# Will this change to a Trainium2 kernel pass its check?

The kernel runs 3 model parts in a row (tinystar, lstm, stablelm) on the 8 cores of one Trainium2 chip. It is written with Tile and Bass and kept as a source tree under src/, which a build step joins into one file. The check builds it, runs it in the instruction-level simulator with the race detector on, and compares the outputs with a reference. The source before the change passes.

## The change

~~~diff
--- a/src/loads.py
+++ b/src/loads.py
@@ -15,9 +15,9 @@
         Gate("kv0"), o0, *up0[:2], *keys[0:2], *up0[2:], down0[0], keys[2], down0[1], kv1, keys[3], down0[2], keys[4],
         down0[3], q1, keys[5], o1, keys[6], *up1[:2],
         Gate("kv1"), *keys[7:9], *up1[2:], *keys[9:11], *down1[:2], keys[11], down1[2], *keys[12:16], down1[3],
-        w_in, w_back, lstm_o, so, sq,
-        Gate("xt"), sk,
-        Gate("state0"), sv,
-        Gate("state1"), *values,
+        w_in, w_back, lstm_o,
+        Gate("xt"), sq,
+        Gate("state0"), sk,
+        Gate("state1"), sv, so, *values,
     ]
 
--- a/src/lstm/state.py
+++ b/src/lstm/state.py
@@ -4,10 +4,10 @@
 def load_state(core, ins):
     arena, nc = core.arena, core.nc
     h0 = arena.tile("h0", [SEQS, WIDTH], BF16, name="h0")
-    nc.sync.dma_start(out=h0[:], in_=ins["lstm_h0"][:, :].rearrange("(j c) n -> c j n", c=8))
+    nc.gpsimd.dma_start(out=h0[:], in_=ins["lstm_h0"][:, :].rearrange("(j c) n -> c j n", c=8))
     c0 = arena.tile("c0", [SEQS, P], BF16, name="c0")
     mine = ins["lstm_c0"][:, :].rearrange("(j c) (b u) -> b c j u", c=8, u=P)[bass.ds(core.pid, 1)].squeeze(0)
-    nc.sync.dma_start(out=c0[:], in_=mine)
+    nc.gpsimd.dma_start(out=c0[:], in_=mine)
     return h0, c0
 def turn_state(core, h0, c0):
     arena, nc, eye = core.arena, core.nc, core.consts.eye
--- a/src/schedule.py
+++ b/src/schedule.py
@@ -28,9 +28,9 @@
         core.consts.load("step", "spread", "split")
         late = []
         def load_rest():
-            core.stable_gains = Columns(core, "stable_gains", 8, stablelm_weights.column_vectors(ins), core.nc.sync)
+            core.stable_gains = Columns(core, "stable_gains", 8, stablelm_weights.column_vectors(ins), core.nc.gpsimd)
             rows = lstm_weights.row_vectors(ins, core.pid) + stablelm_weights.row_vectors(ins)
-            core.rows_late = Rows(core, "rows_late", rows, core.nc.sync)
+            core.rows_late = Rows(core, "rows_late", rows, core.nc.gpsimd)
             late.extend([lstm_state.load_state(core, ins), stablelm_weights.load_angles(core, ins)])
         keys = Keys(core, "turn_keys")
         x, (xt, handover_exchange) = tinystar.run(core, x, load_rest, keys.turn_groups)
@@ -43,9 +43,10 @@
         sent = []
         def between(t, rows):
             if t == 2:
-                sent.append(handover.send_output(core, y0))
                 core.spare.add(stablelm.task(core, keys, angles, rows[0], rows[1], outs[2]))
             core.spare.fill(BUDGET[t])
+            if t == 2:
+                sent.append(handover.send_output(core, y0))
             if t == 4:
                 handover.store_output(core, sent[0], outs[0])
         lstm.run(core, loaded, xt, outs[1], between)
--- a/src/stablelm/weights.py
+++ b/src/stablelm/weights.py
@@ -15,7 +15,7 @@
 def load_angles(core, ins):
     raw = core.arena.tile("angles", [P, 2, ROTARY], BF16, name="angles_raw")
     for i, name in enumerate(("cos", "sin")):
-        core.nc.sync.dma_start(out=raw[:, i, :], in_=ins[f"stablelm_{name}"][:, :].to_broadcast([P, ROTARY]))
+        core.nc.gpsimd.dma_start(out=raw[:, i, :], in_=ins[f"stablelm_{name}"][:, :].to_broadcast([P, ROTARY]))
     return raw
 def cast_angles(core, raw):
     out = core.arena.tile("angles_cast", [P, 2, ROTARY], F32, name="angles")
--- a/src/tinystar/handover.py
+++ b/src/tinystar/handover.py
@@ -27,10 +27,10 @@
     marks = exchange.send(parts, "R p f -> S p R f")
     core.stream.open("xt", marks[1])
 def send_output(core, y0):
-    rows = core.arena.tile("outputs", [P, 8, WIDTH], BF16, name="y0_all")
-    send_to_first(core, rows[:], lambda rank: rows[:, rank, :], y0[:])
+    rows = core.nc.dram_tensor("y0_first", [8 * P, WIDTH], BF16)
+    slots = rows[:, :].rearrange("(m c) d -> c m d", c=8)
+    send_to_first(core, rows[:, :], lambda rank: slots[rank], y0[:])
     return rows
 def store_output(core, rows, out):
-    target = out[:, :].rearrange("(m c) d -> m (c d)", c=8)
-    store_on_first(core, core.nc.sync, target, rows[:].rearrange("m c d -> m (c d)"))
+    store_on_first(core, core.nc.sync, out[:, :], rows[:, :])
 
~~~

## Review

The change moves loads between queues, reorders gated weight loads and sends y0 to a DRAM tensor. What does src/schedule.py show of the order in which load_rest, tinystar.run and between are called?

~~~text
$ cat -n src/schedule.py | sed -n '1,70p'
1	from contextlib import ExitStack
2	from src.common.core import Core
3	from src.common.stream import Stream
4	from src.common.vectors import Columns, Rows
5	from src.loads import bulk
6	from src.lstm import layer as lstm
7	from src.lstm import state as lstm_state
8	from src.lstm import weights as lstm_weights
9	from src.stablelm import layer as stablelm
10	from src.stablelm import weights as stablelm_weights
11	from src.stablelm.cache import Keys
12	from src.tinystar import handover
13	from src.tinystar import layer as tinystar
14	from src.tinystar import weights as tinystar_weights
15	BUDGET = (2.3, 1.2, 5, 6, 6, 6, 6, 6)
16	def run(tc, ins, outs):
17	    with ExitStack() as stack:
18	        core = Core(stack, tc)
19	        stack.enter_context(tc.manual_schedule())
20	        x = tinystar.load_tokens(core, ins)
21	        core.stream = Stream(core, bulk(core, ins))
22	        core.stream.start("q0")
23	        core.load_consts()
24	        core.consts.load("eye")
25	        core.gains = Columns(core, "gains", 6, tinystar_weights.column_vectors(ins), core.nc.scalar)
26	        core.consts.cast("eye")
27	        core.rows = Rows(core, "rows", tinystar_weights.row_vectors(ins), core.nc.scalar)
28	        core.consts.load("step", "spread", "split")
29	        late = []
30	        def load_rest():
31	            core.stable_gains = Columns(core, "stable_gains", 8, stablelm_weights.column_vectors(ins), core.nc.sync)
32	            rows = lstm_weights.row_vectors(ins, core.pid) + stablelm_weights.row_vectors(ins)
33	            core.rows_late = Rows(core, "rows_late", rows, core.nc.sync)
34	            late.extend([lstm_state.load_state(core, ins), stablelm_weights.load_angles(core, ins)])
35	        keys = Keys(core, "turn_keys")
36	        x, (xt, handover_exchange) = tinystar.run(core, x, load_rest, keys.turn_groups)
37	        loaded, angles = late
38	        y0 = handover.round_output(core, x)
39	        handover.send_input(core, y0, handover_exchange)
40	        keys.role = "late"
41	        keys.turn_groups(1)
42	        core.spare.add(keys.task())
43	        sent = []
44	        def between(t, rows):
45	            if t == 2:
46	                sent.append(handover.send_output(core, y0))
47	                core.spare.add(stablelm.task(core, keys, angles, rows[0], rows[1], outs[2]))
48	            core.spare.fill(BUDGET[t])
49	            if t == 4:
50	                handover.store_output(core, sent[0], outs[0])
51	        lstm.run(core, loaded, xt, outs[1], between)
52	        core.spare.finish()
~~~

The hook order in src/schedule.py is known from lines 44 to 50, with send_output at t == 2 and store_output at t == 4; the helpers that these two call are not shown there. Which files of src/ define or use send_to_first, store_on_first and dram_tensor?

~~~text
$ grep -rnE 'send_to_first|store_on_first|dram_tensor|class Exchange|y0_all|"outputs"' src
src/tinystar/handover.py:1:from src.common.exchange import Gather, send_to_first, store_on_first
src/tinystar/handover.py:30:    rows = core.arena.tile("outputs", [P, 8, WIDTH], BF16, name="y0_all")
src/tinystar/handover.py:31:    send_to_first(core, rows[:], lambda rank: rows[:, rank, :], y0[:])
src/tinystar/handover.py:35:    store_on_first(core, core.nc.sync, target, rows[:].rearrange("m c d -> m (c d)"))
src/common/plan.py:58:    ("outputs", 12288),
src/common/exchange.py:30:def send_to_first(core, out, slot, mine):
src/common/exchange.py:41:def store_on_first(core, engine, out, source):
src/lstm/output.py:2:from src.common.exchange import Gather, send_to_first, store_on_first
src/lstm/output.py:40:    rows = core.nc.dram_tensor(f"y1_from{first}", [SEQS * n, 8 * P], BF16)
src/lstm/output.py:42:    send_to_first(core, rows[:, :], lambda rank: slots[rank], mine)
src/lstm/output.py:43:    store_on_first(core, core.nc.sync, out[SEQS * first : SEQS * (first + n), :], rows[:, :])
src/stablelm/output.py:2:from src.common.exchange import Gather, send_to_first, store_on_first
src/stablelm/output.py:21:    send_to_first(core, rows[:], lambda rank: rows[:, rank, :], mine[:])
src/stablelm/output.py:22:    store_on_first(core, nc.sync, out[:, :], rows[:].rearrange("b r f -> b (r f)"))
~~~

The grep showed the helpers defined at src/common/exchange.py lines 30 and 41, and src/lstm/output.py already making a DRAM tensor at line 40 and sending into it at line 42. What does src/common/exchange.py do for semaphores, waits and engines in send_to_first and store_on_first?

~~~text
$ cat -n src/common/exchange.py | sed -n '1,70p'
1	from concourse import mybir
2	from concourse.libnrt import ArmIdentity, PhysicalAddress, logical_to_physical_core_id
3	from concourse.replica_groups import get_dma_mask_from_physical
4	from src.common.types import CORES, GROUP
5	class Gather:
6	    def __init__(self, core, outs, stream=None):
7	        self.outs = outs
8	        self.manager = core.tc.collective(replica_groups=GROUP, shared_outs=outs, sems=len(outs), stream=stream)
9	        self.collective = self.manager.__enter__()
10	    def send(self, parts, pattern, sizes=None):
11	        cc, sent = self.collective, []
12	        for recv, out, mine in zip(cc.sems, self.outs, parts):
13	            inc = cc.remote_dma_broadcast_einops(out, mine, remote_sem=recv, repeat=pattern, sizes=sizes)
14	            sent.append((recv, inc, out))
15	        marks = [cc.wait_inc(recv, inc, acquire=[out]) for recv, inc, out in sent]
16	        self.manager.__exit__(None, None, None)
17	        return marks
18	def route_to_first(arm):
19	    rank = arm.logical % CORES
20	    phys = logical_to_physical_core_id(arm.logical - rank, arm.node_id_4)
21	    first = PhysicalAddress.from_phys(phys, arm.node_id_4)
22	    return rank, first.pnc, first.rid, get_dma_mask_from_physical(arm.pa.phys, first.phys)
23	def arriving_on_first():
24	    sums = {}
25	    for k in range(128):
26	        rank, _, _, mask = route_to_first(arm := ArmIdentity(k, n=128))
27	        sums.setdefault(arm.logical - rank, []).append(bin(mask).count("1"))
28	    (total,) = {sum(counts) for counts in sums.values()}
29	    return total
30	def send_to_first(core, out, slot, mine):
31	    tc, ties_none = core.tc, dict(stream="first", alternate_barrier_sems=True)
32	    with tc.collective(replica_groups=GROUP, shared_outs=[out], sems=2, **ties_none) as cc:
33	        recv, sent = cc.sems
34	        for arm in tc.SwitchCoreId([mybir.EngineType.Pool], n=128):
35	            rank, pid, routing_id, mask = route_to_first(arm)
36	            route = dict(pid=pid, routing_id=routing_id, dma_engine_mask=mask)
37	            cc.remote_dma(slot(rank), mine, remote_sem=recv, local_sem=sent, **route)
38	            cc.wait_inc(sent, bin(mask).count("1"), acquire_for_writing=[mine])
39	            if rank == 0:
40	                cc.wait_inc(recv, arriving_on_first(), acquire=[out])
41	def store_on_first(core, engine, out, source):
42	    engine.dma_start(out=out, in_=source, cond=core.pid < 1)
~~~

src/common/exchange.py lines 30 to 42 showed a collective on stream first with alternating barrier semaphores, remote sends and wait_inc calls inside an arm switch on Pool, and a conditional store on the passed engine. Which lines of src/ name the other collectives, streams and the Pool engine's users?

~~~text
$ grep -rnE 'Gather\(|collective|stream=|gpsimd|Pool|send_to_first\(|\.send\(' src
src/tinystar/handover.py:16:    return tiles, Gather(core, [t[:].rearrange("p r k m -> p r (k m)") for t in tiles])
src/tinystar/handover.py:27:    marks = exchange.send(parts, "R p f -> S p R f")
src/tinystar/handover.py:31:    send_to_first(core, rows[:], lambda rank: rows[:, rank, :], y0[:])
src/tinystar/layer.py:19:    nc.gpsimd.memset(qt[HEAD:P, :], 0.0)
src/tinystar/layer.py:21:        nc.gpsimd.memset(kt[v][HEAD:P, :, :], 0.0)
src/tinystar/layer.py:22:    nc.gpsimd.memset(kt[1][HEAD : HEAD + 3, :, :], 1.0)
src/tinystar/layer.py:23:    nc.gpsimd.memset(core.vo[:, :, HEAD : HEAD + 1], 1.0)
src/tinystar/layer.py:30:        exchange = Gather(core, [every[:]])
src/tinystar/project.py:27:    (mark,) = exchange.send([mine[:]], "R (j m) f -> S (R m) j f", sizes={"m": 16})
src/tinystar/attend.py:23:        nc.gpsimd.tensor_copy(self.kt2[0:HEAD, :, :], self.kt1[0:HEAD, :, :])
src/tinystar/attend.py:24:        nc.gpsimd.tensor_copy(self.vo[:, :, 0:HEAD], every[:, :, HEAD : 2 * HEAD])
src/common/norm.py:12:    nc.gpsimd.tensor_scalar(rstd[:], moments[:, 1:2], eps, None, ALU.add)
src/common/norm.py:13:    nc.gpsimd.tensor_tensor(rstd[:], rstd[:], core.half[:], ALU.pow)
src/common/core.py:14:        self.nc.gpsimd.memset(self.half[:], -0.5)
src/common/consts.py:19:        nc.gpsimd.memset(self.ones[:], 1.0)
src/common/consts.py:25:                nc.gpsimd.memset(out[:], 0.0)
src/common/exchange.py:6:    def __init__(self, core, outs, stream=None):
src/common/exchange.py:8:        self.manager = core.tc.collective(replica_groups=GROUP, shared_outs=outs, sems=len(outs), stream=stream)
src/common/exchange.py:9:        self.collective = self.manager.__enter__()
src/common/exchange.py:11:        cc, sent = self.collective, []
src/common/exchange.py:30:def send_to_first(core, out, slot, mine):
src/common/exchange.py:31:    tc, ties_none = core.tc, dict(stream="first", alternate_barrier_sems=True)
src/common/exchange.py:32:    with tc.collective(replica_groups=GROUP, shared_outs=[out], sems=2, **ties_none) as cc:
src/common/exchange.py:34:        for arm in tc.SwitchCoreId([mybir.EngineType.Pool], n=128):
src/lstm/step.py:50:        self.exchange = Gather(core, [self.tile[:]], "state")
src/lstm/step.py:52:        (mark,) = self.exchange.send([mine[:]], "R p f -> S p R f")
src/lstm/output.py:30:    exchange = Gather(core, [rows[:]], "rows")
src/lstm/output.py:33:    (mark,) = exchange.send([mine[:]], "R (c j) u -> S (j c) R u", sizes={"c": 8})
src/lstm/output.py:42:    send_to_first(core, rows[:, :], lambda rank: slots[rank], mine)
src/stablelm/output.py:13:    exchange = Gather(core, [every[:].rearrange("p r i b -> p r (i b)")], "rows")
src/stablelm/output.py:14:    exchange.send([mix[:].rearrange("p i b -> p (i b)")], "R p f -> S p R f")
src/stablelm/output.py:21:    send_to_first(core, rows[:], lambda rank: rows[:, rank, :], mine[:])
src/stablelm/project.py:7:    core.nc.gpsimd.tensor_copy(x[0:96, :], first[:].rearrange("s r u -> s (r u)"))
src/stablelm/project.py:65:    nc.gpsimd.memset(out[:], 0.0)
src/stablelm/attend.py:43:    core.nc.gpsimd.memset(out[:], 0.0)
~~~

The grep for the helpers placed the arena plan in src/common/plan.py, where outputs has 12288 bytes at line 58. Which regions of the arena lie over each other there, and where do the weights of stablelm lie?

~~~text
$ cat -n src/common/plan.py | sed -n '1,80p'
1	SBUF_BYTES = 192 * 1024
2	BANK_BYTES = 2048
3	SLOT = 9216
4	SLOTS = 8
5	SPOTS = {}
6	def _lay(first, table, limit=SBUF_BYTES):
7	    for name, size in table:
8	        assert name not in SPOTS and first % 32 == 0, name
9	        SPOTS[name] = (first, size)
10	        first += size
11	    assert first <= limit, f"{table[-1][0]} ends at {first}, {first - limit} bytes too far"
12	    return first
13	def _share(name, owner):
14	    SPOTS[name] = SPOTS[owner]
15	_ring = _lay(0, [
16	    ("fixed", 32),
17	    ("consts", 2688),
18	    ("gains", 384),
19	    ("stable_gains", 128),
20	    ("angles", 32),
21	    ("rows_late", 2816),
22	    ("small", 1024),
23	    ("state", 3072),
24	    ("cell", 768),
25	    ("state_mine", 384),
26	    ("stable_gains_rows", 2048),
27	    ("h0", 2048),
28	    ("c0", 256),
29	])
30	_keys = _lay(_ring, [("ring", SLOT * SLOTS)])
31	_work = _lay(_keys, [("keys", 65536)])
32	_lay(_work, [
33	    ("kt", 4096),
34	    ("vo", 2048),
35	    ("qt", 3072),
36	    ("x", 3072),
37	    ("xn", 1536),
38	    ("h", 1536),
39	    ("kv_all", 2048),
40	    ("pt", 3072),
41	    ("mix", 1536),
42	    ("mixed", 768),
43	    ("hid", 6144),
44	    ("rows", 9728),
45	    ("wkv", 1536),
46	])
47	_share("const_raw", "hid")
48	_share("kv", "mixed")
49	_share("x_first", "mix")
50	_share("gains_rows", "x")
51	_share("y0t", "hid")
52	_late = _lay(_work, [
53	    ("xt", 9216),
54	    ("x_mine", 1536),
55	    ("step", 3456),
56	    ("y1_mine", 2048),
57	    ("y1", 4096),
58	    ("outputs", 12288),
59	    ("sx", 2048),
60	    ("query_blocks", 2048),
61	    ("v_new", 512),
62	    ("scores", 2048),
63	    ("top", 256),
64	    ("spread_max", 512),
65	])
66	_share("y0", "sx")
67	_share("x_raw", "query_blocks")
68	_share("y2_mine", "v_new")
69	_share("smix", "spread_max")
70	LATE_WEIGHTS = {"sk": 0, "sv": 8192, "w_in": 36864, "w_back": 45056, "lstm_o": 53248, "so": 55296, "sq": 63488}
71	_gap = _ring + 16384
72	_lay(_gap, [
73	    ("sxn", 2048),
74	    ("sh", 4096),
75	    ("qk", 2048),
76	    ("turning", 1024),
77	    ("product", 1024),
78	    ("sq", 512),
79	    ("angles_cast", 64),
80	], _gap + 20480)
~~~

src/common/plan.py line 66 places y0 on the bytes of sx, and the grep of Pool's users showed a gpsimd copy in src/stablelm/project.py at line 7. What does src/stablelm/project.py show of when the tile in sx is made and written?

~~~text
$ cat -n src/stablelm/project.py | sed -n '1,75p'
1	from src.common.matmul import accumulate
2	from src.common.norm import normalize
3	from src.common.types import ACT, ALU, BF16, F32, P, X
4	from src.stablelm.config import BLOCKS, EPS, HEAD, HEADS, MINE, ROTARY, SEQS, UNIQUE
5	def take_rows(core, first, second):
6	    x = core.arena.tile("sx", [P, UNIQUE], BF16, name="sx")
7	    core.nc.gpsimd.tensor_copy(x[0:96, :], first[:].rearrange("s r u -> s (r u)"))
8	    core.nc.vector.tensor_copy(x[96:P, :], second[0:32, :, :].rearrange("s r u -> s (r u)"))
9	    return x
10	def normed(core, x):
11	    arena, nc = core.arena, core.nc
12	    xn = arena.tile("sxn", [P, UNIQUE], BF16, name="sxn")
13	    normalize(core, xn[:], x[:], UNIQUE, EPS, "s", chunk=512)
14	    h = arena.tile("sh", [P, 2, BLOCKS, SEQS], BF16, name="sh")
15	    view = xn[:].rearrange("t (p k) -> t k p", k=BLOCKS)
16	    banks = [arena.bank("late", [P, BLOCKS // 2, SEQS], BF16, turn=j, name=f"sh_bank{j}") for j in range(2)]
17	    for k in range(BLOCKS):
18	        nc.tensor.transpose(banks[k // 4][:, k % 4, :], view[:, k, :], core.consts.eye[:])
19	    for k in range(BLOCKS // 2):
20	        for a in range(2):
21	            for j in (k, k + 4):
22	                source, out = banks[j // 4][:, j % 4, :], h[:, a, j, :]
23	                gain, bias = core.stable_gains.at("g", a, j), core.stable_gains.at("b", a, j)
24	                if j < 4:
25	                    nc.vector.tensor_scalar(out, source, gain, bias, ALU.mult, ALU.add)
26	                else:
27	                    nc.scalar.activation(out, source, ACT.Identity, bias=bias, scale=gain)
28	    return h
29	def queries_keys_values(core, h):
30	    bank = core.arena.bank("qkv", [P, 3, MINE], F32, name="sqkv_bank")
31	    ones = core.consts.ones[0:1, 0:SEQS]
32	    for i, name in enumerate(("q", "k", "v")):
33	        w = core.stream.get(f"s{name}")
34	        pairs = [(h[:, a, k, :], w[:, BLOCKS * a + k, :]) for a in range(2) for k in range(BLOCKS)]
35	        accumulate(core.nc, bank[:, i, :], pairs + [(ones, core.rows_late.at(f"s_b_{name}", 0, MINE))])
36	        yield 2.1
37	    return bank
38	def rotated(core, bank, angles):
39	    arena, nc = core.arena, core.nc
40	    qk = arena.tile("qk", [P, 2 * HEADS, HEAD], F32, name="qk")
41	    source = bank[:, 0:2, :].rearrange("b i (h e) -> b (i h) e", e=HEAD)
42	    nc.scalar.copy(qk[:, :, 2 * ROTARY :], source[:, :, 2 * ROTARY :])
43	    shape = [P, 2 * HEADS, ROTARY]
44	    cos, sin = (angles[:, i, :].unsqueeze(1).to_broadcast(shape) for i in range(2))
45	    lo, hi = source[:, :, 0:ROTARY], source[:, :, ROTARY : 2 * ROTARY]
46	    part = lambda i: arena.tile("turning", shape, F32, at=256 * i, name=f"turning{i}")
47	    a, b, c, d = (part(i) for i in range(4))
48	    nc.vector.tensor_tensor(a[:], lo, cos, ALU.mult)
49	    nc.vector.tensor_tensor(b[:], hi, sin, ALU.mult)
50	    nc.vector.tensor_tensor(c[:], hi, cos, ALU.mult)
51	    nc.vector.tensor_tensor(d[:], lo, sin, ALU.mult)
52	    nc.vector.tensor_tensor(qk[:, :, 0:ROTARY], a[:], b[:], ALU.subtract)
53	    nc.vector.tensor_tensor(qk[:, :, ROTARY : 2 * ROTARY], c[:], d[:], ALU.add)
54	    return qk
55	def new_scores(core, qk):
56	    arena, nc = core.arena, core.nc
57	    product = arena.tile("product", [P, HEADS, HEAD], F32, name="product")
58	    nc.vector.tensor_tensor(product[:], qk[:, 0:HEADS, :], qk[:, HEADS:, :], ALU.mult)
59	    out = arena.tile("small", [P, HEADS], F32, at=384, name="new_scores")
60	    nc.vector.tensor_reduce(out[:], product[:], X, ALU.add)
61	    return out
62	def turned_queries(core, qk):
63	    arena, nc = core.arena, core.nc
64	    out = arena.tile("query_blocks", [P, SEQS, 2, 2, 2], BF16, name="query_blocks")
65	    nc.gpsimd.memset(out[:], 0.0)
66	    q = arena.tile("sq", [P, MINE], BF16, name="sq")
67	    nc.vector.tensor_copy(q[:].rearrange("b (h e) -> b h e", e=HEAD), qk[:, 0:HEADS, :])
68	    bank = arena.bank("odd", [P, 2, SEQS], BF16, name="sq_bank")
69	    for i in range(2):
70	        nc.tensor.transpose(bank[:, i, :], q[:, i * P : (i + 1) * P], core.consts.eye[:])
71	    for half in range(2):
72	        for par in range(2):
73	            target = out[half * HEAD : (half + 1) * HEAD, :, half, :, par].rearrange("e b i -> e i b")
74	            source = bank[par * HEAD : (par + 1) * HEAD, :, :]
75	            (nc.vector.tensor_copy if par else nc.scalar.copy)(target, source)
~~~

The plan lines 66 and 70 gave y0 shared with sx and fixed offsets for the late weights. Where in src/ are the spare queue, its fill method and the order of its tasks defined?

~~~text
$ grep -rnE 'class Spare|def fill|def add|def finish|yield|spare|def task' src
src/tinystar/residual.py:5:def add_projected(core, x, lhs, rhs, n, bias, tag):
src/tinystar/residual.py:15:def feed_forward(core, i, x, h, spare, times):
src/tinystar/residual.py:25:            spare()
src/schedule.py:42:        core.spare.add(keys.task())
src/schedule.py:47:                core.spare.add(stablelm.task(core, keys, angles, rows[0], rows[1], outs[2]))
src/schedule.py:48:            core.spare.fill(BUDGET[t])
src/schedule.py:52:        core.spare.finish()
src/common/core.py:10:        self.spare = Background()
src/common/tasks.py:4:    def add(self, task):
src/common/tasks.py:6:    def fill(self, budget):
src/common/tasks.py:13:    def finish(self, task=None):
src/stablelm/layer.py:6:def task(core, keys, angles, first, second, out):
src/stablelm/layer.py:10:    yield 5.0
src/stablelm/layer.py:11:    bank = yield from project.queries_keys_values(core, h)
src/stablelm/layer.py:18:    yield 4.0
src/stablelm/layer.py:19:    s = yield from attend.scores(core, keys, queries)
src/stablelm/layer.py:24:    yield 6.0
src/stablelm/layer.py:25:    mix = yield from attend.mixed(core, weights, diagonal, v_new)
src/stablelm/project.py:36:        yield 2.1
src/stablelm/cache.py:28:            yield 0.6
src/stablelm/cache.py:33:    def task(self):
src/stablelm/cache.py:35:            yield from self.turn()
src/stablelm/attend.py:18:                yield 0.9
src/stablelm/attend.py:85:                yield 0.9
~~~

project.py line 6 makes tile sx on the bytes of y0, and the spare helper lives in src/common/tasks.py. How does fill at src/common/tasks.py line 6 choose between queued tasks and spend the budget, so that the position of sx relative to send_output can be worked out?

~~~text
$ cat -n src/common/tasks.py | sed -n '1,30p'
1	class Background:
2	    def __init__(self):
3	        self.tasks = []
4	    def add(self, task):
5	        self.tasks.append(task)
6	    def fill(self, budget):
7	        while budget > 0 and self.tasks:
8	            cost = next(self.tasks[0], None)
9	            if cost is None:
10	                self.tasks.pop(0)
11	            else:
12	                budget -= cost
13	    def finish(self, task=None):
14	        while self.tasks and (task is None or task in self.tasks):
15	            self.fill(1e9) if task is None else self.fill(1e-9)
~~~

The grep listed a key task in src/stablelm/cache.py at line 33 with a yield of 0.6 at line 28, and it is added first in src/schedule.py line 42. How many yields does this task make before the stablelm task begins?

~~~text
$ cat -n src/stablelm/cache.py | sed -n '1,60p'
1	from src.common.plan import values_spot
2	from src.common.stream import Load
3	from src.common.types import BF16, P
4	from src.stablelm.config import GROUP_SEQS, GROUPS, SEQS
5	def group(cache, g):
6	    view = cache[:, :, :, :].rearrange("b h (sh sl) e -> (h sh) b (sl e)", sl=4)
7	    return view[:, g * GROUP_SEQS : (g + 1) * GROUP_SEQS, :]
8	def flat(tile):
9	    return tile[:].rearrange("p b a n -> p b (a n)")
10	def key_load(ins, g):
11	    return Load(f"keys{g}", [P, GROUP_SEQS, 2, P], [(flat, group(ins["stablelm_k_past"], g))], "keys", 4096 * g)
12	def value_load(ins, g):
13	    return Load(f"values{g}", [P, GROUP_SEQS, 2, P], [(flat, group(ins["stablelm_v_past"], g))], *values_spot(g))
14	class Keys:
15	    def __init__(self, core, role):
16	        self.core, self.tiles, self.role = core, [], role
17	    def turn(self, engines="VS"):
18	        core, nc, g = self.core, self.core.nc, len(self.tiles)
19	        tile = core.stream.get(f"keys{g}", ahead=1)
20	        self.tiles.append(tile)
21	        for half in range(2):
22	            bank = core.arena.bank(self.role, [P, 4, 2, P], BF16, turn=half, name=f"keys_bank{g}{half}")
23	            for b in range(4):
24	                for a in range(2):
25	                    nc.tensor.transpose(bank[:, b, a, :], tile[:, 4 * half + b, a, :], core.consts.eye[:])
26	            copy = nc.vector.tensor_copy if engines[half] == "V" else nc.scalar.copy
27	            copy(tile[:, 4 * half : 4 * half + 4, :, :], bank[:])
28	            yield 0.6
29	    def turn_groups(self, n, engines="VS"):
30	        for _ in range(n):
31	            for _ in self.turn(engines):
32	                pass
33	    def task(self):
34	        while len(self.tiles) < GROUPS:
35	            yield from self.turn()
~~~

tasks.py shows that fill runs the key task to its end first and then the stablelm task, if budget remains. src/schedule.py line 36 passes load_rest and keys.turn_groups into tinystar.run, of src/tinystar/layer.py. How many key groups are turned in this run?

~~~text
$ cat -n src/tinystar/layer.py | sed -n '1,70p'
1	from concourse import bass
2	from src.common.types import BF16, F32, P
3	from src.common.exchange import Gather
4	from src.tinystar.attend import Attention
5	from src.tinystar.config import HEAD, HEADS, LAYERS, TOKENS, WIDTH
6	from src.tinystar.handover import open_handover
7	from src.tinystar.project import keys_and_values, normed, queries
8	from src.tinystar.residual import attention_output, feed_forward
9	def load_tokens(core, ins):
10	    raw = core.arena.tile("x_first", [P, WIDTH], BF16, name="x_first")
11	    rows = ins["tinystar_x"].rearrange("(m c) d -> c m d", c=8)
12	    core.nc.sync.dma_start(out=raw[:], in_=rows[bass.ds(core.pid, 1), :, :].squeeze(0))
13	    return raw
14	def padded(core):
15	    arena, nc = core.arena, core.nc
16	    qt = arena.tile("qt", [P, TOKENS * HEADS], BF16, name="qt")
17	    kt = [arena.tile("kt", [P, 8, P], BF16, at=2048 * v, name=f"kt{v}") for v in range(2)]
18	    core.vo = arena.tile("vo", [P, 8, P], BF16, name="vo")
19	    nc.gpsimd.memset(qt[HEAD:P, :], 0.0)
20	    for v in range(2):
21	        nc.gpsimd.memset(kt[v][HEAD:P, :, :], 0.0)
22	    nc.gpsimd.memset(kt[1][HEAD : HEAD + 3, :, :], 1.0)
23	    nc.gpsimd.memset(core.vo[:, :, HEAD : HEAD + 1], 1.0)
24	    return qt, kt
25	def run(core, x, load_rest, turn_keys):
26	    raw, x = x, core.arena.tile("x", [P, WIDTH], F32, name="x")
27	    core.warm(16, "wide")
28	    for i in range(LAYERS):
29	        every = core.arena.tile("kv_all", [P, 8, 2 * HEAD], BF16, name=f"kv_all{i}")
30	        exchange = Gather(core, [every[:]])
31	        before = None if i else lambda: core.gains.turn("total")
32	        h = normed(core, x if i else raw, i, "g_a", "b_a", f"a{i}", before)
33	        if i == 0:
34	            core.nc.scalar.copy(x[:], raw[:])
35	            qt, kt = padded(core)
36	        keys_and_values(core, i, h, every, exchange)
37	        queries(core, i, h, qt)
38	        attention = Attention(core, i, qt, kt)
39	        if i == 0:
40	            core.consts.cast("step", "spread", "split")
41	            core.stream.start("up01")
42	            load_rest()
43	            core.warm(3, "total")
44	        else:
45	            turn_keys(1, "VS")
46	            core.warm(4, "total")
47	        attention.take(every)
48	        mix = attention.run()
49	        attention_output(core, i, x, mix)
50	        if i == LAYERS - 1:
51	            handover = open_handover(core)
52	        turn_keys(2, "SS")
53	        h = normed(core, x, i, "g_m", "b_m", f"m{i}")
54	        feed_forward(core, i, x, h, lambda: turn_keys(1, "VV"), 1 + i)
55	        if i == 0:
56	            core.stable_gains.turn("total")
57	        turn_keys(2, "SS")
58	    return x, handover
~~~

Whether a late reader of y0 blocks, is refused, or reads the new tile is not shown by src/ lines read so far. Which lines in docs/ speak of pool.tile with an offset together with reading an older tile or of manual_schedule refusing an order?

~~~text
$ grep -rnE 'offset=N|offset=.*(older|earlier|previous|tile)|manual_schedule.*(dead|refus|order)|(placed|older|earlier) tile' docs
(library or docs, not printed)
~~~

The docs search pointed to docs/trainium-docs/programming-models/02-tile.md lines 48 to 61 for placed tiles, and line 184 for manual schedules, on engines keeping the written order. What do lines 44 to 66 say about a tile used after a later tile on its bytes is written?

~~~text
$ cat -n docs/trainium-docs/programming-models/02-tile.md | sed -n '44,66p'
(library or docs, not printed)
~~~

By Tile's page (02-tile.md), the first write to a tile placed with offset= is held back until the last use of every tile that was written before it on the same bytes, and in a manual_schedule region without engines= every engine keeps the order of the kernel's source. The weights order, DRAM landing and gpsimd loads remain partly open, yet the y0 and sx order decides.

## Verdict

1. The change moves send_output behind spare.fill at t == 2, lands y0 in DRAM, moves small loads to gpsimd and reorders so, sq, sk and sv.
2. Before, Pool sent y0 (exchange.py lines 34 to 38) before the stablelm task could run. plan.py line 66 puts y0 on the bytes of sx, and take_rows (project.py lines 6 and 7) writes sx first on gpsimd.
3. Key groups turned before t = 0: tinystar/layer.py lines 45, 52 and 57 give 4 + 5 = 9, schedule.py line 41 adds 1, and the spare calls of line 54 can only add to that. So at most 6 of 16 remain. At 0.6 per half, budgets 2.3 and 1.2 turn 4 + 2 halves, or 3 groups. At most 3 groups, 3.6, remain for the budget of 5.
4. So fill at t == 2 reaches take_rows, which stands before the 5.0 yield (stablelm/layer.py line 10; likely, since line 11 already uses h), before send_output. Tile makes sx wait for the last use of y0, but that use stands behind the sx copy on Pool under manual_schedule. The two wait on each other: deadlock.
5. The DRAM landing matches the calls src/lstm/output.py already makes (lines 40, 42 and 43); its ordering stays open. So do the gpsimd loads with core.pid and the bytes under sq, sk, sv and so. They weigh less than step 4.

Forecast: deadlock.

## The check

~~~text
tile_stack_tinystar_lstm_stablelm.py: 36 modules, 1320 lines
E   concourse.bass_interp.DeadlockException: Deadlock detected!
E   Tile w_values0_2913 (needed by I-4883, InstRemoteWaitInc from src/common/stream.py:46) is waiting for a slot of tag 'offset=15680 bytes=4096 bufs=1 align_bytes=32' of pool 'arena' (bufs=1); live tiles on the bytes of that tag's free slots: w_sk_2202.
E   Tile sx_2477 (needed by I-2478, InstTensorCopy from src/stablelm/project.py:7) is waiting for a slot of tag 'offset=187584 bytes=2048 bufs=1 align_bytes=32' of pool 'arena' (bufs=1); live tiles on the bytes of that tag's free slots: y0_1982.
E   If tiles on the same bytes must be live at the same time, give one of them other bytes, for example with offset= or a larger ring window.
Core 0 deadlocked waiting for tile slot w_values0_2913 (space=SB, bytes=524288, tag=Some("offset=15680 bytes=4096 bufs=1 align_bytes=32_arena_95")) in I-4883
Core 0 deadlocked waiting for tile slot sx_2477 (space=SB, bytes=262144, tag=Some("offset=187584 bytes=2048 bufs=1 align_bytes=32_arena_95")) in I-2478
Core 0 deadlocked waiting for tile slot sx_2477 (space=SB, bytes=262144, tag=Some("offset=187584 bytes=2048 bufs=1 align_bytes=32_arena_95")) in I-2479
(cores stuck: [0]; every core's waits and its program are in check.log)
1 failed
~~~

## Finding the cause

The check reports the cycle at the build: sx waits for y0, and w_values0 waits for w_sk. Whether the second wait is a consequence of the first is not shown. Which lines of check.log name the waits of w_sk, y0, sx and values0?

~~~text
$ grep -rnE 'y0_1982|sx_2477|w_sk_2202|w_values0_2913|I-2478' check.log
3:Core 0, ins I-2482, InstBNStats from src/common/norm.py:8 deadlocked waiting for instruction I-2478, InstTensorCopy from src/stablelm/project.py:7 to complete in instruction I-2482
5:Core 0, ins I-2483, InstBNStats from src/common/norm.py:8 deadlocked waiting for instruction I-2478, InstTensorCopy from src/stablelm/project.py:7 to complete in instruction I-2483
11:Core 0, ins I-2487, InstTensorScalarPtr from src/common/norm.py:12 deadlocked waiting for instruction I-2478, InstTensorCopy from src/stablelm/project.py:7 to start in instruction I-2487
13:Core 0, ins I-2489, InstTensorScalarPtr from src/common/norm.py:14 deadlocked waiting for instruction I-2478, InstTensorCopy from src/stablelm/project.py:7 to complete in instruction I-2489
805:Core 0, ins I-3155, InstDMACopy from src/stablelm/output.py:8 deadlocked waiting for instruction I-2478, InstTensorCopy from src/stablelm/project.py:7 to complete in instruction I-3155
25290:Core 0, ins I-4657, BassTilePoolBoundary (release boundary of pool arena) from src/schedule.py:17 deadlocked waiting for instruction I-2478, InstTensorCopy from src/stablelm/project.py:7 to complete in instruction I-4657
28259:Core 0, ins I-5333, BassTileRelease from test_sim_stack_tinystar_lstm_stablelm.py::865 deadlocked waiting for instruction I-2478, InstTensorCopy from src/stablelm/project.py:7 to complete in instruction I-5333
28309:Core 0, ins I-5354, BassTileRelease from test_sim_stack_tinystar_lstm_stablelm.py::865 deadlocked waiting for instruction I-2478, InstTensorCopy from src/stablelm/project.py:7 to complete in instruction I-5354
30502:Core 0 deadlocked waiting for tile slot w_values0_2913 (space=SB, bytes=524288, tag=Some("offset=15680 bytes=4096 bufs=1 align_bytes=32_arena_95")) in instruction I-4883
30503:Core 0 deadlocked waiting for tile slot sx_2477 (space=SB, bytes=262144, tag=Some("offset=187584 bytes=2048 bufs=1 align_bytes=32_arena_95")) in instruction I-2478
30504:Core 0 deadlocked waiting for tile slot sx_2477 (space=SB, bytes=262144, tag=Some("offset=187584 bytes=2048 bufs=1 align_bytes=32_arena_95")) in instruction I-2479
31562:I-2205:  SP DMACopy out=[sym_ap(w_sk_2202)] in=[sym_ap(stablelm_w_k)] queue=qSPDynamicHW mode=Copy oob_is_err=True cce_op=AluOpType.bypass single_packet=False ant_dge_precooked=True  update:S[landed6]+=16 layer=timed_kernel
31563:I-2206:  SP DMACopy no_sync_deps=[I-2205] out=[sym_ap(w_sk_2202)] in=[sym_ap(stablelm_w_k)] queue=qSPDynamicHW mode=Copy oob_is_err=True cce_op=AluOpType.bypass single_packet=False ant_dge_precooked=True  update:S[landed6]+=16 layer=timed_kernel
31566:I-2522:  PL RemoteDMAHostgenTriggerAnt deps=[I-1983,I-94] no_sync_deps=[I-2520,I-2519] wait:S[monotonic_252]>=R[Pool_monotonic_252_cnt] out=[sym_ap(y0_first)] in=[sym_ap(y0_1982)] local_sem_update=SyncUpdate(sync_type='semaphore', id=115, ant_name='collective_2_88', update_mode='sem-add-imm', update_value=8, upda
[cut]
~~~

The message names y0_1982 as the tile live on the bytes of sx, and the changed handover.py no longer makes a tile in outputs according to the diff. Which lines of src/ still make tiles in outputs, y0, mix, pt or y0t?

~~~text
$ grep -rnE '"(outputs|y0|mix|pt|y0t|sx|mixed|x_first)"' src
src/tinystar/handover.py:7:    y0 = core.arena.tile("y0", [P, WIDTH], BF16, name="y0")
src/tinystar/handover.py:23:        packed = arena.tile("y0t", [P, KT, hi - lo], BF16, at=at, name=f"y0t{i}")
src/tinystar/layer.py:10:    raw = core.arena.tile("x_first", [P, WIDTH], BF16, name="x_first")
src/tinystar/attend.py:7:        self.mix = core.arena.tile("mix", [P, PAIRS, TOKENS], BF16, name=f"mix{i}")
src/tinystar/attend.py:58:        pt = core.arena.tile("pt", [P, ROWS], BF16, at=768 * (j % 4), name=f"pt{self.i}{b}{j}")
src/tinystar/attend.py:75:        mixed = self.mixed[b] = core.arena.tile("mixed", [P, TILES, HEAD], BF16, at=384 * place, name=f"mixed{self.i}{b}")
src/common/plan.py:40:    ("pt", 3072),
src/common/plan.py:41:    ("mix", 1536),
src/common/plan.py:42:    ("mixed", 768),
src/common/plan.py:48:_share("kv", "mixed")
src/common/plan.py:49:_share("x_first", "mix")
src/common/plan.py:51:_share("y0t", "hid")
src/common/plan.py:58:    ("outputs", 12288),
src/common/plan.py:59:    ("sx", 2048),
src/common/plan.py:66:_share("y0", "sx")
src/stablelm/project.py:6:    x = core.arena.tile("sx", [P, UNIQUE], BF16, name="sx")
~~~

The other slot wait of the message concerns w_values0 behind w_sk, and the gates state0 and state1 decide when those loads are written. Where does src/lstm/step.py open these gates?

~~~text
$ cat -n src/lstm/step.py | sed -n '1,60p'
1	from src.common.exchange import Gather
2	from src.common.types import ACT, ALU, BF16, F32, P
3	from src.lstm.config import KT, SEQS
4	I, F, G, O = range(4)
5	def inputs(xt, t, k):
6	    part, t = (xt[0], t) if t < 2 else (xt[1], t - 2)
7	    return part[:, :, k % 6, 12 * t : 12 * (t + 1)]
8	class Gates:
9	    def __init__(self, core, t):
10	        self.core, self.t = core, t
11	        turn = 2 * (t % 2)
12	        self.banks = [core.arena.bank("gates", [P, 2, SEQS], F32, turn=turn + j, name=f"gates{t}{j}") for j in range(2)]
13	    def part(self, gate):
14	        return self.banks[gate // 2][:, gate % 2, :]
15	    def matmul(self, gate, lhsT, rhs, start=False, stop=False):
16	        self.core.nc.tensor.matmul(self.part(gate), lhsT, rhs, start=start, stop=stop, skip_group_check=True)
17	    def drive(self, xt, w_in):
18	        core = self.core
19	        ones = core.consts.ones[0:1, 0:SEQS]
20	        for gate in range(4):
21	            self.matmul(gate, core.rows_late.at("gates", P * gate, P), ones, start=gate % 2 == 0)
22	            for k in range(KT):
23	                self.matmul(gate, w_in[:, k, gate, :], inputs(xt, self.t, k))
24	    def recur(self, state, w_back):
25	        for gate in range(4):
26	            for k in range(KT):
27	                self.matmul(gate, w_back[:, k, gate, :], state[:, k, :], stop=k == KT - 1)
28	    def close(self, cell):
29	        core, nc, t = self.core, self.core.nc, self.t
30	        temp = lambda name, i, n=1: core.arena.tile("step", [P, n, SEQS], F32, at=384 * i, name=f"{name}{t}")
31	        half, g, o = temp("half", 0, 2), temp("g", 2), temp("o", 3)
32	        kept, added, twice, bent, opened = (temp(name, 4 + i) for i, name in enumerate(("kept", "added", "twice", "bent", "opened")))
33	        nc.scalar.activation(half[:], self.banks[0][:], ACT.Tanh, scale=0.5)
34	        nc.vector.scalar_tensor_tensor(kept[:, 0, :], half[:, F, :], 1.0, cell[:], ALU.add, ALU.mult)
35	        nc.scalar.activation(g[:, 0, :], self.part(G), ACT.Tanh)
36	        nc.vector.scalar_tensor_tensor(added[:, 0, :], half[:, I, :], 1.0, g[:, 0, :], ALU.add, ALU.mult)
37	        nc.scalar.activation(o[:, 0, :], self.part(O), ACT.Tanh, scale=0.5)
38	        nc.vector.tensor_tensor(twice[:], kept[:], added[:], ALU.add)
39	        nc.scalar.activation(bent[:], twice[:], ACT.Tanh, scale=0.5)
40	        nc.vector.tensor_scalar(opened[:], o[:], 0.5, 0.5, ALU.mult, ALU.add)
41	        mine = core.arena.tile("state_mine", [P, SEQS], BF16, at=192 * (t % 2), name=f"mine{t}")
42	        nc.vector.tensor_tensor(mine[:], opened[:, 0, :], bent[:, 0, :], ALU.mult)
43	        after = core.arena.tile("cell", [P, SEQS], F32, at=384 * ((t + 1) % 2), name=f"cell{t + 1}")
44	        nc.vector.tensor_scalar(after[:], twice[:, 0, :], 0.5, None, ALU.mult)
45	        return after, mine
46	class NextState:
47	    def __init__(self, core, t):
48	        self.core, self.t = core, t
49	        self.tile = core.arena.tile("state", [P, KT, SEQS], BF16, at=1536 * ((t + 1) % 2), name=f"state{t + 1}")
50	        self.exchange = Gather(core, [self.tile[:]], "state")
51	    def share(self, mine):
52	        (mark,) = self.exchange.send([mine[:]], "R p f -> S p R f")
53	        self.core.stream.open(f"state{self.t}", mark)
54	        return self.tile
~~~

check.log shows sx_2477, first written on Pool by I-2478, and the Pool send I-2522 that still reads y0_1982; step.py line 53 opens the state gates within each step. The grep shows no tile in outputs any more. Does placing y0 there remove both slot waits?

The message names sx_2477, needed by I-2478 (project.py line 7), waiting behind y0_1982. plan.py line 66 puts y0 on the bytes of sx. The moved send_output now follows core.spare.fill(BUDGET[t]) at t == 2. That fill reaches the stablelm task, whose take_rows writes sx on Pool in I-2478. A send that reads y0, I-2522 in check.log, also stands on Pool, behind it in the written order. So sx waits for the last use of y0 and that use waits for Pool to pass sx. The move in src/schedule.py set it off. The wait of w_values0 behind w_sk likely follows, since the sk matmuls need rows normed from sx.

~~~diff
--- a/src/common/plan.py
+++ b/src/common/plan.py
@@ -63,7 +63,7 @@
     ("top", 256),
     ("spread_max", 512),
 ])
-_share("y0", "sx")
+_share("y0", "outputs")
 _share("x_raw", "query_blocks")
 _share("y2_mine", "v_new")
 _share("smix", "spread_max")
~~~

The build likely gets past both slot waits, because y0 then lies on the bytes that the DRAM landing freed, apart from sx and y0t. The kernel likely passes; the late store of y0_first and the gpsimd loads remain the less certain parts.

~~~text
tile_stack_tinystar_lstm_stablelm.py: 36 modules, 1320 lines
Relative error of output 0 in the simulator: 4.516e-03
Relative error of output 1 in the simulator: 4.788e-03
Relative error of output 2 in the simulator: 5.883e-03
1 passed
~~~

## Why

In src/schedule.py the change moved send_output behind core.spare.fill(BUDGET[t]) at t == 2. That fill reached take_rows, whose gpsimd copy I-2478 (src/stablelm/project.py line 7) writes sx. src/common/plan.py line 66 put y0 on the bytes of sx, and the send I-2522, which reads y0, stood later on Pool. So sx_2477 waited for y0_1982, still to be read behind that copy, and Tile's scheduler stopped at the build. Placing y0 in outputs, with the rest of the change kept, passed. The wait of w_values0 behind w_sk vanished with the same patch; no run tested it separately.

In these versions, y0 and sx on the same bytes held with the y0 sends written before the Pool copy into sx and failed with them after it, while that later position held once y0 had other bytes.

Read before the verdict: src/schedule.py:1-70, src/common/exchange.py:1-70, src/common/plan.py:1-80, src/stablelm/project.py:1-75, src/common/tasks.py:1-30, src/stablelm/cache.py:1-60, src/tinystar/layer.py:1-70, docs/trainium-docs/programming-models/02-tile.md:44-66.
